# Will this change to a Trainium2 kernel pass its check?

The kernel runs 3 model parts in a row (whispd, granmoe, helium) on the 8 cores of one Trainium2 chip. It is written with Tile and Bass and kept as a source tree under src/, which a build step joins into one file. The check builds it, runs it in the instruction-level simulator with the race detector on, and compares the outputs with a reference. The source before the change passes.

## The change

~~~diff
--- a/src/common/stream.py
+++ b/src/common/stream.py
@@ -1,7 +1,7 @@
 RING = 8
 class Load:
-    def __init__(self, name, dst, src, after=(), ahead=RING):
-        self.name, self.dst, self.src, self.after, self.ahead = name, dst, src, after, ahead
+    def __init__(self, name, dst, src, after=()):
+        self.name, self.dst, self.src, self.after, self.ahead, self.gap = name, dst, src, after, RING, 0
 def slot(k, i):
     return k.sem(f"stream.{i % RING}")
 def complete(k, engine, i):
@@ -14,6 +14,8 @@
             if before >= 0:
                 complete(k, k.sp, before)
         k.sp.dma_start(out=load.dst, in_=load.src).then_inc(slot(k, i), 16)
+        for _ in range(load.gap):
+            k.sp.nop()
 def need(k, engine, index, name):
     complete(k, engine, index[name])
 
--- a/src/granmoe/experts.py
+++ b/src/granmoe/experts.py
@@ -55,11 +55,11 @@
     hidden(k, 0)
     for e in range(1, EXPERTS):
         products(k, e, ORDERS[e][:4], index)
-        if e < 3:
-            fold.matrix(k, e + 1, 0, index)
-        turned(k, e - 1)
-        if e < 3:
-            fold.matrix(k, e + 1, 1, index)
+        for m in (0, 1):
+            if m == 1:
+                turned(k, e - 1)
+            if e == 1:
+                fold.matrix(k, 3, m, index)
         products(k, e, ORDERS[e][4:], index)
         hidden(k, e)
         down(k, e - 1, index)
--- a/src/pace.py
+++ b/src/pace.py
@@ -1,17 +1,11 @@
 STEPS = (
-    ("wco.0", 5, ()),
-    ("wco.3", 3, ()),
-    ("wup.0", 8, (("kv.vals", 6),)),
-    ("wu0.4", 3, ()),
-    ("wd0.2", 8, (("cross.mix_t", 1),)),
-    ("wu1.0", 3, ()),
-    ("wd1.0", 8, (("mlp.part", 2),)),
-    ("wd1.2", 8, (("hand.act", 1), ("hand.dve", 1))),
+    ("wco.0", 5, 3),
+    ("wg0.0", 5, 8),
+    ("k_cache.0", 8, 0),
 )
 def set(loads):
-    steps, ahead = {name: (n, after) for name, n, after in STEPS}, loads[0].ahead
+    steps, (ahead, gap) = {name: (n, gap) for name, n, gap in STEPS}, (loads[0].ahead, 0)
     for load in loads:
-        ahead, after = steps.pop(load.name, (ahead, ()))
-        load.ahead, load.after = ahead, (*after, *load.after)
+        load.ahead, load.gap = ahead, gap = steps.pop(load.name, (ahead, gap))
     assert not steps, steps
 
--- a/src/schedule.py
+++ b/src/schedule.py
@@ -119,6 +119,7 @@
     handover.scatter(k)
     fold.expert(k, 1, index)
     handover.emit(k)
+    fold.expert(k, 2, index)
 def granmoe(k, index):
     cache.zeros(k)
     exchange.blank_elsewhere(k, k.t.y0_rest, k.t.y1, k.t.y2)
~~~

## Review

Nothing has been printed yet beyond the diff, which drops the after waits from the load steps, adds a gap of nops on the SP queue, and moves two fold calls. Which files make up src/?

~~~text
$ wc -l src/*
    1 src/NAME
  206 src/build.py
   35 src/common/arena.py
   35 src/common/consts.py
   22 src/common/context.py
   49 src/common/exchange.py
   15 src/common/kinds.py
    9 src/common/matmul.py
    3 src/common/order.py
   15 src/common/plan.py
   58 src/common/prenorm.py
   14 src/common/routes.py
   15 src/common/softmax.py
   18 src/common/stream.py
    6 src/common/tables.py
    6 src/common/transpose.py
    7 src/common/vectors.py
    3 src/common/warm.py
   40 src/granmoe/combine.py
    9 src/granmoe/config.py
   67 src/granmoe/experts.py
   20 src/granmoe/fold.py
   19 src/granmoe/loads.py
   35 src/granmoe/plan.py
   48 src/granmoe/tokens.py
   53 src/helium/attend.py
   34 src/helium/cache.py
   11 src/helium/config.py
   28 src/helium/loads.py
   29 src/helium/output.py
   48 src/helium/plan.py
   46 src/helium/qkv.py
   28 src/helium/tokens.py
   24 src/main.py
   16 src/pace.py
  160 src/schedule.py
   29 src/whispd/biases.py
   13 src/whispd/config.py
  100 src/whispd/cross_attn.py
   53 src/whispd/cross_kv.py
   24 src/whispd/cross_q.py
   35 src/whispd/handover.py
   45 src/whispd/loads.py
   47 src/whispd/mlp.py
   34 src/whispd/norms.py
   29 src/whispd/out_proj.py
   62 src/whispd/plan.py
   42 src/whispd/qkv.py
   66 src/whispd/self_attn.py
 1811 total
~~~

The diff shows the stream queue losing its after waits at the steps of src/pace.py. How does src/common/stream.py issue a load, and which semaphore guards its slot?

~~~text
$ cat -n src/common/stream.py | sed -n '1,60p'
1	RING = 8
2	class Load:
3	    def __init__(self, name, dst, src, after=(), ahead=RING):
4	        self.name, self.dst, self.src, self.after, self.ahead = name, dst, src, after, ahead
5	def slot(k, i):
6	    return k.sem(f"stream.{i % RING}")
7	def complete(k, engine, i):
8	    engine.wait_ge(slot(k, i), 16 * (i // RING + 1))
9	def issue(k, loads, first=0, end=None):
10	    for i, load in list(enumerate(loads))[first:end]:
11	        for name, count in load.after:
12	            k.sp.wait_ge(k.sem(name), count)
13	        for before in sorted({i - load.ahead, i - RING}):
14	            if before >= 0:
15	                complete(k, k.sp, before)
16	        k.sp.dma_start(out=load.dst, in_=load.src).then_inc(slot(k, i), 16)
17	def need(k, engine, index, name):
18	    complete(k, engine, index[name])
~~~

The diff adds fold.expert(k, 2, index) after handover.emit in src/schedule.py. In which order does that file place loads, folds and the other phases?

~~~text
$ cat -n src/schedule.py | sed -n '1,80p'
1	from src import pace
2	from src.common import consts, exchange, stream, tables, vectors, warm
3	from src.common.order import wait
4	from src.granmoe import combine, experts, fold
5	from src.granmoe import loads as granmoe_loads
6	from src.granmoe import tokens as granmoe_tokens
7	from src.helium import attend, cache, output
8	from src.helium import loads as helium_loads
9	from src.helium import qkv as helium_qkv
10	from src.helium import tokens as helium_tokens
11	from src.whispd import biases, cross_attn, cross_kv, cross_q, handover, loads, mlp, norms, out_proj, qkv, self_attn
12	NORM = 28
13	def emit(k):
14	    every = loads.weights(k) + granmoe_loads.weights(k) + helium_loads.caches(k) + helium_loads.weights(k)
15	    pace.set(every)
16	    index = {load.name: i for i, load in enumerate(every)}
17	    enter(k, every)
18	    whispd(k, index)
19	    granmoe(k, index)
20	    helium(k, index)
21	    settle(k)
22	def enter(k, every):
23	    stream.issue(k, every, 0, 1)
24	    vectors.fetch(k, k.sp, "gain", loads.group(k, "gain"))
25	    stream.issue(k, every, 1)
26	    tables.logs(k)
27	    k.locate()
28	    vectors.fetch(k, k.pool, "keys", loads.group(k, "keys"))
29	    consts.emit(k)
30	    consts.below_keys(k, 0, 3)
31	    vectors.fetch(k, k.pool, "values", loads.group(k, "values"))
32	    vectors.fetch(k, k.pool, "out", loads.below_x(k))
33	    exchange.meet(k)
34	    for name in ("cross", "mlp"):
35	        vectors.fetch(k, k.pool, name, loads.group(k, name))
36	    vectors.fetch(k, k.pool, "granmoe", granmoe_loads.vectors(k))
37	    vectors.fetch(k, k.pool, "helium", helium_loads.vectors(k))
38	def whispd(k, index):
39	    self_attention(k, index)
40	    cross_attention(k, index)
41	    feed_forward(k, index)
42	def self_attention(k, index):
43	    t = k.t
44	    wait(k, k.pe, ("consts.pool", 1), ("consts.dve", 2))
45	    warm.spin(k, 30, bank=3)
46	    norms.statistics(k, index)
47	    norms.normalize(k)
48	    cross_kv.turned(k, 0, index)
49	    cross_kv.lifted(k, 0)
50	    norms.first_gains(k)
51	    qkv.seed(k)
52	    biases.keys(k)
53	    norms.turn_in(k)
54	    cross_kv.product_keys(k, 0, index)
55	    cross_kv.keys_copied(k, 0)
56	    consts.below_keys(k, 3, 8)
57	    cross_kv.product_values(k, 0, index)
58	    cross_kv.values_copied(k, 0)
59	    qkv.queries(k, index)
60	    qkv.keys(k, index)
61	    cross_kv.turned(k, 1, index)
62	    cross_kv.lifted(k, 1)
63	    self_attn.scores(k)
64	    self_attn.maxima(k)
65	    consts.below_keys(k, 8, 12)
66	    qkv.values(k, index)
67	    self_attn.rows(k)
68	    biases.values(k)
69	    self_attn.shift(k)
70	    self_attn.mix(k)
71	    cross_kv.product_keys(k, 1, index)
72	    self_attn.turned(k)
73	    cross_kv.keys_copied(k, 1)
74	    out_proj.gather(k, "heads", t.mix_t, t.mix_all, ("self.dve", 7))
75	    source_tiles(k, index)
76	    out_proj.project(k, "heads", index, "wo", t.mix_all)
77	def source_tiles(k, index):
78	    for i in range(1, 6):
79	        if i < 5:
80	            cross_kv.turned(k, i + 1, index)
~~~

The diff gives the order: fold 1, handover.emit, fold 2, then the granmoe phase. What does fold.py write, and on which engines?

~~~text
$ cat -n src/granmoe/fold.py | sed -n '1,20p'
1	from src.common.kinds import ADD, FN, MUL
2	from src.common.order import wait
3	from src.common.stream import need
4	from src.granmoe.loads import block
5	REPEAT = 6
6	def matrix(k, e, m, index):
7	    t, w = k.t, ("wg", "wu")[m]
8	    rows = getattr(t, f"{w}{e}")
9	    need(k, k.act, index, f"{w}{e}.{block(REPEAT)}")
10	    need(k, k.dve, index, f"{w}{e}.{block(0)}")
11	    for c in (0, 1):
12	        n = 4 * e + 2 * m + c
13	        gain = lambda slot: t.moe_gain[:, slot : slot + 1]
14	        wait(k, k.act, ("moe.fd", max(n - 1, 0)), ("moe.gain", 1))
15	        k.act.activation(out=t.repeat[:, n % 2, :], in_=rows[:, REPEAT + c, :], func=FN.Copy, scale=gain(REPEAT + c)).then_inc(k.sem("moe.fa"), 1)
16	        wait(k, k.dve, ("moe.fa", n + 1), ("moe.gain", 1))
17	        k.dve.scalar_tensor_tensor(out=rows[:, c, :], in0=rows[:, c, :], scalar=gain(c), in1=t.repeat[:, n % 2, :], op0=MUL, op1=ADD).then_inc(k.sem("moe.fd"), 1)
18	def expert(k, e, index):
19	    for m in (0, 1):
20	        matrix(k, e, m, index)
~~~

The move of fold 2 and fold 3 changes the order in experts.py. Which PSUM tiles, copies and counts do the expert loops of that file use?

~~~text
$ cat -n src/granmoe/experts.py | sed -n '1,67p'
1	from src.common import exchange
2	from src.common.kinds import FN, MUL
3	from src.common.matmul import chain
4	from src.common.order import wait
5	from src.common.stream import need
6	from src.common.transpose import turn
7	from src.granmoe import fold, tokens
8	from src.granmoe.config import EXPERTS
9	from src.granmoe.loads import block
10	ORDERS = (tokens.ORDER, *((2, 3, 4, 5, 0, 1),) * (EXPERTS - 1))
11	def products(k, e, slots, index):
12	    t, ring, order = k.t, e % 2, ORDERS[e]
13	    seen = {(w, block(slot)) for w in ("wg", "wu") for slot in order[: order.index(slots[0])]}
14	    for slot in slots:
15	        if e == 0:
16	            wait(k, k.pe, ("mlp.act", 2), ("mlp.part", 2))
17	            tokens.ready(k, k.pe, slot)
18	        if slot == 0:
19	            wait(k, k.pe, ("moe.fd", 4 * e + 4))
20	        for w, bank, done, used in (("wg", 4, "moe.g", "moe.silu"), ("wu", 6, "moe.u", "moe.hid")):
21	            if slot == order[0] and e >= 2:
22	                wait(k, k.pe, (used, e - 1))
23	            if (w, block(slot)) not in seen:
24	                need(k, k.pe, index, f"{w}{e}.{block(slot)}")
25	                seen.add((w, block(slot)))
26	            last = k.pe.matmul(k.ps[bank + ring][:, :], lhsT=t.h_m[:, slot, :], rhs=getattr(t, f"{w}{e}")[:, slot, :], start=slot == order[0], stop=slot == order[-1], skip_group_check=True)
27	            if slot == order[-1]:
28	                last.then_inc(k.sem(done), 1)
29	def hidden(k, e):
30	    t, ring = k.t, e % 2
31	    wait(k, k.act, ("moe.g", e + 1), ("moe.hid", max(e - 1, 0)), ("moe.rs", 2))
32	    k.act.activation(out=t.silu[:, ring, :], in_=k.ps[4 + ring][:, :], func=FN.Silu, scale=t.moe_rstd[:, 0:1]).then_inc(k.sem("moe.silu"), 1)
33	    wait(k, k.dve, ("moe.u", e + 1), ("moe.silu", e + 1), ("moe.t", max(e - 1, 0)), ("moe.gated", 1))
34	    k.dve.scalar_tensor_tensor(out=t.hidden[:, ring, :], in0=k.ps[6 + ring][:, :], scalar=t.gated[:, e : e + 1], in1=t.silu[:, ring, :], op0=MUL, op1=MUL).then_inc(k.sem("moe.hid"), 1)
35	def turned(k, e):
36	    t, ring = k.t, e % 2
37	    wait(k, k.pe, ("moe.hid", e + 1), ("moe.hid_t", max(e - 1, 0)))
38	    turn(k.pe, [(k.pb[2 + ring][:, 128 * c : 128 * c + 128], t.hidden[:, ring, c:512:4]) for c in range(4)], t.ident).then_inc(k.sem("moe.t"), 1)
39	    wait(k, k.dve, ("moe.t", e + 1))
40	    if e == 0:
41	        exchange.left(k, k.dve, *((name, exchange.WITHIN) for name in ("slices", "heads", "heads2")))
42	    k.dve.tensor_copy(out=t.hidden_t[:, ring], in_=k.pb[2 + ring][:, 0:512].rearrange("f (c t) -> f c t", c=4)).then_inc(k.sem("moe.hid_t"), 1)
43	def down(k, e, index):
44	    t = k.t
45	    wait(k, k.pe, ("moe.hid_t", e + 1))
46	    for n in (0, 1):
47	        for c in range(4):
48	            if n == 0:
49	                need(k, k.pe, index, f"wd{e}.{c}")
50	            last = chain(k.pe, k.ps[n][:, :], [(t.hidden_t[:, e % 2, c, :], getattr(t, f"wd{e}")[:, c, 512 * n : 512 * n + 512])], opens=e == 0 and c == 0)
51	        if e == EXPERTS - 1:
52	            last.then_inc(k.sem("moe.y"), 1)
53	def emit(k, index):
54	    products(k, 0, ORDERS[0], index)
55	    hidden(k, 0)
56	    for e in range(1, EXPERTS):
57	        products(k, e, ORDERS[e][:4], index)
58	        if e < 3:
59	            fold.matrix(k, e + 1, 0, index)
60	        turned(k, e - 1)
61	        if e < 3:
62	            fold.matrix(k, e + 1, 1, index)
63	        products(k, e, ORDERS[e][4:], index)
64	        hidden(k, e)
65	        down(k, e - 1, index)
66	    turned(k, EXPERTS - 1)
67	    down(k, EXPERTS - 1, index)
~~~

The removed after waits name wup.0, wd0.2, wd1.0 and wd1.2, which likely guard reused SBUF. Where does src/whispd/plan.py place its tiles?

~~~text
$ cat -n src/whispd/plan.py | sed -n '1,62p'
1	from src.common import plan as shared
2	from src.common.arena import lay
3	from src.common.kinds import BF16, F32
4	STREAM, _ = lay("stream", 0, [
5	    ("wq", [128, 6, 192], BF16),
6	    ("wk", [128, 6, 192], BF16),
7	    ("wv", [128, 6, 192], BF16),
8	    ("mem", [128, 6, 768], BF16),
9	    ("wck", [128, 6, 192], BF16),
10	    ("wcv", [128, 6, 192], BF16),
11	    ("wo", [128, 6, 768], BF16),
12	    ("wcq", [128, 6, 192], BF16),
13	    ("wco", [128, 6, 768], BF16),
14	    ("wup", [128, 6, 768], BF16),
15	    ("wdown", [128, 6, 768], BF16),
16	])
17	CONSTS, CONSTS_END = lay("consts", shared.END, [
18	    ("rows", [1, 3456], BF16),
19	    ("gains_in", [128, 36], BF16),
20	    ("gains", [128, 36], F32),
21	    ("k_bias", [128, 2, 3], F32),
22	    ("v_bias", [128, 2, 192], BF16),
23	])
24	STATE, STATE_END = lay("state", 0, [
25	    ("x", [97, 2, 768], BF16),
26	    ("xn", [96, 2, 768], BF16),
27	    ("h_t", [128, 6, 192], BF16),
28	    ("ln_stats", [96, 2, 2, 6], F32),
29	    ("ln_mean", [96, 2, 2], F32),
30	    ("ln_rstd", [96, 2], F32),
31	    ("ln_shift", [96, 1], F32),
32	    ("neg", [96, 3], BF16),
33	    ("neg9", [96, 9], F32),
34	    ("inverse", [96, 3], F32),
35	    ("queries", [128, 3, 96], BF16),
36	    ("keys", [128, 3, 192], BF16),
37	    ("values", [96, 2, 3, 65], BF16),
38	    ("probs", [96, 2, 288], BF16),
39	    ("mixed", [96, 192], BF16),
40	    ("mix_t", [32, 576], BF16),
41	    ("mix_all", [128, 6, 96], BF16),
42	    ("queries_c", [128, 3, 96], BF16),
43	    ("keys_c", [128, 12, 3, 128], BF16),
44	    ("values_c", [128, 12, 208], BF16),
45	    ("mem_t", [128, 2, 6, 128], BF16),
46	    ("mix_t2", [32, 576], BF16),
47	    ("mix_all2", [128, 6, 96], BF16),
48	    ("slices", [96, 768], BF16),
49	    ("y0", [128, 768], BF16),
50	])
51	AT = {name: at for name, _, _, _, at in STATE}
52	OVER_X, _ = lay("state", AT["x"], [("probs_c", [128, 3, 12, 96], BF16)])
53	OVER_PROBS, _ = lay("state", AT["x"], [("quarter_x", [96, 768], F32)])
54	OVER_KEYS, _ = lay("state", AT["keys_c"], [
55	    ("hid_t", [128, 6, 96], BF16),
56	    ("part", [96, 768], BF16),
57	])
58	OWN, OVER_END = lay("state", AT["keys_c"] + 7680, [("own", [24, 768], BF16)])
59	AT |= {name: at for name, _, _, _, at in OVER_KEYS}
60	assert OVER_END <= AT["values_c"]
61	OVER_MEM, _ = lay("state", AT["mem_t"] + 1536, [("y0_rest", [64, 768], BF16)])
62	PLACES = STREAM + CONSTS + STATE + OWN + OVER_MEM + OVER_X + OVER_PROBS + OVER_KEYS
~~~

The expert loads follow those of whispd by line 14 of src/schedule.py. Which after waits do they carry on their own?

~~~text
$ cat -n src/granmoe/loads.py | sed -n '1,19p'
1	from src.common.stream import Load
2	from src.granmoe.config import BLOCKS, EXPERTS
3	def vectors(k):
4	    gain = k.ins["granmoe_g_m"]
5	    rows = [(k.t.moe_gain_in[:, s : s + n], gain[f : f + 128 * n].rearrange("(p c) -> p c", c=n)) for s, f, n in BLOCKS]
6	    return rows + [(k.t.gates[:], k.ins["granmoe_gates"][:, :])]
7	def block(slot):
8	    return slot // 2 * 2
9	def weights(k):
10	    out = []
11	    for e in range(EXPERTS):
12	        for short, name in (("wg", "gate"), ("wu", "up")):
13	            src, dst = k.ins["granmoe_w_" + name], getattr(k.t, f"{short}{e}")
14	            for s, f, n in BLOCKS:
15	                rows = src[e, f : f + 128 * n, :].rearrange("(p c) n -> p c n", c=n)
16	                out += [Load(f"{short}{e}.{s + c}", dst[:, s + c : s + c + 2, :], rows[:, c : c + 2, :]) for c in range(0, n, 2)]
17	        rows, dst = k.ins["granmoe_w_down"][e].rearrange("(p c) n -> p c n", c=4), getattr(k.t, f"wd{e}")
18	        out += [Load(f"wd{e}.{c}", dst[:, c, :], rows[:, c, :]) for c in range(4)]
19	    return out
~~~

The helium loads come last by line 14 of src/schedule.py. Which after waits and targets do the caches and weights have?

~~~text
$ cat -n src/helium/loads.py | sed -n '1,28p'
1	from src.common.stream import Load
2	READ_OUT = (("kv.pv", 6),)
3	READ_OUT2 = (("cq.pe", 1), ("heads2.pe", 2))
4	def vectors(k):
5	    t = k.t
6	    rows = [(t.hel_gain_in[:].rearrange("p (h c) -> p h c", h=2), k.ins["helium_g_a"].rearrange("(h p c) -> p h c", h=2, c=8))]
7	    for out, name in ((t.cos_in, "cos"), (t.sin_in, "sin")):
8	        src = k.ins["helium_" + name].rearrange("o i -> i o")
9	        rows += [(out[odd:128:2, :], src) for odd in (0, 1)]
10	    return rows
11	def caches(k):
12	    out = []
13	    for name in ("k", "v"):
14	        src, dst = k.ins[f"helium_{name}_past"].rearrange("b o s e -> s (b o) e"), getattr(k.t, name + "_cache")
15	        out += [Load(f"{name}_cache.{n}", dst[:, 8 * n : 8 * n + 8, :], src[:, 8 * n : 8 * n + 8, :], READ_OUT) for n in range(3)]
16	    return out
17	def weights(k):
18	    t, out = k.t, []
19	    for name, pieces in (("q", 4), ("k", 2), ("v", 2)):
20	        src = k.ins["helium_w_" + name].rearrange("(h p c) n -> p h c n", h=2, c=8)
21	        dst = getattr(t, f"w{name}_h")[:].rearrange("p (h c) n -> p h c n", h=2)
22	        n = 16 // pieces
23	        for i in range(pieces):
24	            h, c = divmod(n * i, 8)
25	            out.append(Load(f"w{name}_h.{i}", dst[:, h, c : c + n, :], src[:, h, c : c + n, :], READ_OUT))
26	    after, src = (*READ_OUT2, ("x2", 16)), k.ins["helium_w_o"].rearrange("(j p) n -> p j n", p=128)
27	    out += [Load(f"woh.{i}", t.woh[:, 4 * i : 4 * i + 4, :], src[:, 4 * i : 4 * i + 4, :], after) for i in range(4)]
28	    return out
~~~

The helium caches may be loaded onto space that earlier tiles use. Where does src/helium/plan.py place its tiles?

~~~text
$ cat -n src/helium/plan.py | sed -n '1,48p'
1	from src.common.arena import lay
2	from src.common.kinds import BF16, F32
3	from src.granmoe import plan as before
4	from src.whispd import plan as whispd
5	STREAM, _ = lay("stream", 0, [
6	    ("wq_h", [128, 16, 256], BF16),
7	    ("wk_h", [128, 16, 128], BF16),
8	    ("wv_h", [128, 16, 128], BF16),
9	    ("k_cache", [128, 24, 128], BF16),
10	    ("v_cache", [128, 24, 128], BF16),
11	    ("woh", [128, 16, 256], BF16),
12	    ("keys_t", [128, 24, 130], BF16),
13	    ("q_sparse", [128, 1560], BF16),
14	    ("x2_in", [24, 1024], BF16),
15	    ("x2", [24, 1024], BF16),
16	    ("mix_ht", [128, 2, 24], BF16),
17	    ("mix_hall", [128, 16, 24], BF16),
18	    ("y_t", [128, 2, 24], BF16),
19	    ("y_own", [24, 256], BF16),
20	    ("y2", [24, 8, 256], BF16),
21	])
22	CONSTS, _ = lay("consts", before.CONSTS_END, [
23	    ("hel_gain_in", [128, 16], BF16),
24	    ("hel_gain", [128, 16], F32),
25	    ("cos_in", [128, 1], BF16),
26	    ("sin_in", [128, 1], BF16),
27	    ("turn_by", [128, 4], F32),
28	    ("turned_cos", [128, 128], BF16),
29	    ("turn_all", [128, 128], BF16),
30	])
31	LOW, LOW_END = lay("state", before.LOW_END, [
32	    ("h_h", [128, 16, 24], BF16),
33	    ("squares", [128, 192], BF16),
34	    ("hel_rstd", [128, 24], F32),
35	    ("qk_t", [128, 72], BF16),
36	    ("v_t", [128, 24], BF16),
37	    ("v_new", [24, 128], BF16),
38	    ("hel_max", [64, 1], F32),
39	    ("hel_sum", [64, 1], F32),
40	    ("weights", [64, 129], F32),
41	    ("shares", [64, 129], BF16),
42	    ("shares_t", [128, 24, 2], BF16),
43	    ("newest", [64, 24], BF16),
44	    ("newest_t", [24, 24, 2], BF16),
45	    ("ones_all", [128, 128], BF16),
46	])
47	assert LOW_END <= whispd.AT["keys_c"]
48	PLACES = STREAM + CONSTS + LOW
~~~

The plans give wo the stream bytes 20736 to 29952 and v_cache 22528 to 28672, and besides the slot waits of the stream the cache loads carry kv.pv 6 alone. The removed waits likely also ordered reads of wo. Hazards: that overwrite, fold order blocking, slot counts. Which matmuls read wo and what do they increment in src/whispd/out_proj.py?

~~~text
$ cat -n src/whispd/out_proj.py | sed -n '1,29p'
1	from src.common import exchange
2	from src.common.kinds import ds
3	from src.common.matmul import chain, row
4	from src.common.order import wait
5	from src.common.stream import need
6	from src.whispd.config import B_CO, ROWS
7	HALVES = ((0, 0, 512), (1, 512, 768))
8	def seed_x(k, index):
9	    need(k, k.pe, index, "x")
10	    wait(k, k.pe, ("vec.out", 32), ("consts.pool", 4), ("bias.dve", 3), ("kv.keys", 4))
11	    x = k.t.x[:].rearrange("q p d -> q (p d)")
12	    for bank, lo, hi in HALVES:
13	        chain(k.pe, k.ps[bank][0:ROWS, 0 : hi - lo], [(k.t.seat[:], x[:, ds(k.at.pe_half + lo, hi - lo)])], opens=True)
14	def seed_bias(k):
15	    wait(k, k.pe, ("vec.mlp", 80), ("ln_c.dve", 5), ("ln_c.act", 3))
16	    for bank, lo, hi in HALVES:
17	        row(k.pe, k.ps[bank][0:ROWS, 0 : hi - lo], k.t.ones[0:1, 0:96], k.t.rows[0:1, B_CO + lo : B_CO + hi])
18	def gather(k, name, src, out, after):
19	    wait(k, k.pool, after)
20	    exchange.within_half(k, name, lambda g, member: (out[32 * g : 32 * g + 32].rearrange("p j q -> p (j q)"), src[:]))
21	def project(k, name, index, weights, mixed):
22	    w = getattr(k.t, weights)
23	    for i in range(6):
24	        need(k, k.pe, index, f"{weights}.{i}")
25	    exchange.landed(k, k.pe, name, exchange.WITHIN)
26	    for bank, lo, hi in HALVES:
27	        chain(k.pe, k.ps[bank][0:ROWS, 0 : hi - lo], [(mixed[:, j, :], w[:, j, lo:hi]) for j in range(6)]).then_inc(k.sem(name + ".pe"), 1)
28	def residual(k, name):
29	    return [(k.ps[bank][0:ROWS, 0 : hi - lo], lo, [(name + ".pe", bank + 1)]) for bank, lo, hi in HALVES]
~~~

Lines 75 to 76 of src/schedule.py put the reads of wo after source_tiles. Where on its engine does src/whispd/cross_kv.py increment kv.pv, and is the sixth increment before the reads of wo?

~~~text
$ cat -n src/whispd/cross_kv.py | sed -n '1,53p'
1	from src.common import exchange
2	from src.common.matmul import chain
3	from src.common.order import wait
4	from src.common.stream import need
5	from src.common.transpose import turn
6	from src.whispd import biases
7	from src.whispd.config import E, HEADS, WIDE
8	from src.whispd.qkv import pair_and_third
9	OWN = 6
10	PIECES = ((0, 4), (4, 6))
11	KEYS = (6, 0, 6, 5, 6, 5)
12	VALUES = (0, 2, 3, 2, 3, 2)
13	def values(t, i):
14	    return t.values_c[:, i, 0 : HEADS * WIDE].rearrange("p (h e) -> p h e", h=HEADS)
15	def turned(k, i, index):
16	    t = k.t
17	    need(k, k.pe, index, f"mem.{(0, 1, 1, 3, 3, 3)[i]}")
18	    wait(k, k.pe, ("kv.mem_t", i))
19	    turn(k.pe, [(k.pb[7][:, c * 128 : c * 128 + 128], t.mem[:, i, c:768:6]) for c in range(6)], t.ident).then_inc(k.sem("kv.turned"), 1)
20	def lifted(k, i):
21	    t = k.t
22	    wait(k, k.act, ("kv.turned", i + 1), ("kv.pv", max(i - 1, 0)))
23	    k.act.copy(out=t.mem_t[:, i % 2], in_=k.pb[7][:, 0:768].rearrange("p (c r) -> p c r", c=6)).then_inc(k.sem("kv.mem_t"), 1)
24	def product_keys(k, i, index):
25	    t, ps, mem_t = k.t, k.ps[KEYS[i]], k.t.mem_t[:, i % 2]
26	    if i == 0:
27	        need(k, k.pe, index, "wck.0")
28	        wait(k, k.pe, ("bias.dve", 2))
29	    wait(k, k.pe, ("kv.keys", max(2 * i - 2, 0)), ("kv.mem_t", i + 1))
30	    for n, (out, cols) in enumerate(pair_and_third(ps, 128)):
31	        last = chain(k.pe, out, [(t.wck[:, c, cols], mem_t[:, c, :]) for c in range(6)], opens=n == 0)
32	    last.then_inc(k.sem("kv.pk"), 1)
33	def product_values(k, i, index):
34	    t, mem_t = k.t, k.t.mem_t[:, i % 2]
35	    if i == 0:
36	        need(k, k.pe, index, "wcv.0")
37	    wait(k, k.pe, ("kv.vals", max(i - 1, 0)), ("kv.mem_t", i + 1))
38	    chain(k.pe, k.ps[VALUES[i]][:, 0:192], [(mem_t[:, c, :], t.wcv[:, c, :]) for c in range(6)], opens=True).then_inc(k.sem("kv.pv"), 1)
39	def keys_copied(k, i):
40	    wait(k, k.dve, ("kv.pk", i + 1), ("bias.dve", 2))
41	    biases.keys_out(k, k.t.keys_c[0:E, i], k.ps[KEYS[i]], 0, 128, k.sem("kv.keys"))
42	def values_copied(k, i):
43	    wait(k, k.act, ("kv.pv", i + 1))
44	    by_head = k.ps[VALUES[i]][:, 0:192].rearrange("r (h e) -> r h e", h=HEADS)
45	    k.act.copy(out=values(k.t, i)[:, :, 0:E], in_=by_head).then_inc(k.sem("kv.vals"), 1)
46	def piece(k, n):
47	    t, (lo, hi) = k.t, PIECES[n]
48	    wait(k, k.pool, ("kv.keys", 2 * hi), ("kv.vals", hi))
49	    flat = lambda ap: ap.rearrange("p i h e -> p (i h e)")
50	    exchange.across_halves(k, f"kv.in{n}", [
51	        (flat(t.keys_c[0:E, OWN + lo : OWN + hi]), flat(t.keys_c[0:E, lo:hi])),
52	        tuple(t.values_c[:, a + lo : a + hi].rearrange("p i w -> p (i w)") for a in (OWN, 0)),
53	    ])
~~~

The kv.pv count of six is reached before wo is read, so that count does not cover the reads. Could another wait order them, as set out by src/whispd/cross_attn.py around the first step and cross.mix_t?

~~~text
$ cat -n src/whispd/cross_attn.py | sed -n '34,100p'
34	def row_copy(k, h):
35	    k.act.wait_ge(k.sem("cross.r"), h + 1)
36	    k.act.copy(out=k.t.queries_c[E : E + 1, h, :], in_=k.ps[4][E : E + 1, h * 96 : h * 96 + 96]).then_inc(k.sem("cross.row"), 1)
37	def shifted(k, h, j):
38	    t, u = k.t, ROUNDS * h + j
39	    bank = k.ps[SHIFTED[u % 2]]
40	    wait(k, k.pe, ("cross.exp", u - 1) if u >= 2 else ("kv.vals", 6))
41	    wait(k, k.pe, ("cross.row", h + 1))
42	    for i in range(4):
43	        last = k.pe.matmul(bank[:, i * 96 : i * 96 + 96], lhsT=t.keys_c[:, 4 * j + i, h, :], rhs=t.queries_c[:, h, :], start=i == 0, stop=True, skip_group_check=True)
44	    last.then_inc(k.sem("cross.st"), 1)
45	    k.act.wait_ge(k.sem("cross.st"), u + 1)
46	    out = t.probs_c[:, h, 4 * j : 4 * j + 4, :]
47	    softmax.weights(k.act, out, bank[:, 0:384].rearrange("r (i q) -> r i q", i=4), SCALE).then_inc(k.sem("cross.exp"), 1)
48	def _mixed(k, h):
49	    return k.ps[3 if h == HEADS - 1 else 6][0:ROWS, h * WIDE : h * WIDE + WIDE]
50	def mix(k, h):
51	    t = k.t
52	    for i in range(TILES):
53	        if i % 4 == 0:
54	            wait(k, k.pe, ("cross.exp", ROUNDS * h + i // 4 + 1))
55	        last = chain(k.pe, _mixed(k, h), [(t.probs_c[:, h, i, :], values(t, i)[:, h, :])], opens=h in (0, HEADS - 1) and i == 0)
56	    if h > 0:
57	        last.then_inc(k.sem("cross.pv"), 1)
58	def emit(k, beside):
59	    for n in range(4):
60	        scores(k, n)
61	        if n == 1:
62	            beside()
63	        if n > 1:
64	            warm.spin(k, 4, bank=6)
65	    max_row(k, 0)
66	    row_copy(k, 0)
67	    scores(k, 4)
68	    shifted(k, 0, 0)
69	    scores(k, 5)
70	    shifted(k, 0, 1)
71	    shifted(k, 0, 2)
72	    scores(k, 6)
73	    max_row(k, 1)
74	    row_copy(k, 1)
75	    scores(k, 7)
76	    shifted(k, 1, 0)
77	    scores(k, 8)
78	    mix(k, 0)
79	    shifted(k, 1, 1)
80	    shifted(k, 1, 2)
81	    max_row(k, 2)
82	    row_copy(k, 2)
83	    mix(k, 1)
84	    for j in range(ROUNDS):
85	        shifted(k, 2, j)
86	    mix(k, 2)
87	def finish(k):
88	    t, d = k.t, k.sem("cross.div")
89	    by_head = lambda ap: ap.rearrange("q (h e) -> q h e", h=HEADS)
90	    two, one = slice(0, HEADS - 1), slice(HEADS - 1, HEADS)
91	    bias, at = t.v_bias[0:ROWS, 0, :], 0
92	    for n, (some, bank) in enumerate(((two, 6), (one, 3))):
93	        wait(k, k.dve, ("cross.pv", n + 1))
94	        mixed = by_head(k.ps[bank][0:ROWS, 0 : HEADS * WIDE])[:, some, :]
95	        softmax.divide(k.dve, by_head(t.mixed[:])[:, some, :], mixed, t.inverse[:, some], d, at, bias[:, E * some.start : E * some.stop])
96	        at += 1 + some.stop - some.start
97	    wait(k, k.pe, ("cross.div", at))
98	    turn(k.pe, [(k.pb[2][0:32, j * 96 : j * 96 + 96], t.mixed[:, j:192:6]) for j in range(6)], t.ident).then_inc(k.sem("cross.turned"), 1)
99	    wait(k, k.dve, ("cross.turned", 1))
100	    k.dve.tensor_copy(out=t.mix_t2[:], in_=k.pb[2][0:32, 0:576]).then_inc(k.sem("cross.mix_t"), 1)
~~~

In cross_attn.py DVE raises cross.mix_t after PE's cross.turned, and src/schedule.py (lines 39, 40 and 76) places cross attention after the reads of wo, so it was a covering wait.

## Verdict

1. src/pace.py loses its SP waits, among them cross.mix_t 1, mlp.part 2 and hand.act/hand.dve 1. Slot waits and each load's own after remain; nops order nothing.
2. Stream offsets: six tensors of 2304 or 9216 bytes before wo (wq, wk, wv, mem, wck, wcv) sum to 3*2304+9216+2*2304 = 20736; wo ends at 29952. Before k_cache lie 8192+4096+4096 = 16384 bytes; it ends at 22528, v_cache at 28672. k_cache.2 starts at 16384+2*2048 = 20480. So k_cache.2 and v_cache.0 to .2 overwrite wo.
3. PE reads wo in out_proj.project "heads" (src/schedule.py line 76), after source_tiles has issued the sixth kv.pv increment (src/whispd/cross_kv.py line 38). Formerly cross.mix_t 1 followed wo's reads through PE order, cross.turned and DVE.
4. Now these loads carry only READ_OUT, kv.pv 6 (src/helium/loads.py lines 2 and 15). Slot waits prove only earlier DMAs. Nothing orders the overwrite after wo's reads: this fires, even if simulated time is late enough. woh is covered by cq.pe 1 and heads2.pe 2; wq_h to wv_h end at 16384, below wo.
5. Folds: the order 1, 2, 3 is kept, so moe.fa, moe.fd and repeat parity match; slot 0 of expert e waits moe.fd 4e+4. The expert loads wait for no consumer, so no cycle was found. Stream slots keep the i-8 wait.
6. Open: the detector's full rule was not read; an unordered overwrite is likely reported. Step 4 weighs most.

Forecast: data race.

## The check

~~~text
tile_stack_whispd_granmoe_helium.py: 47 modules, 1650 lines
E   concourse.bass_interp.WorkerRaceCondition: Worker process crashed during simulation: 3 (exit code 1), 8 (exit code 1)
E   Worker 3 raised bass_rust.RaceCondition: Single-core race (core 2)
E   READ(timed_kernel/wo_111) without proper synchronization with prior op WRITE(timed_kernel/k_cache_186) that updates stream.4 to 176, but this READ only waited on stream.4 >= 32. The prior op is SDMA packets on HWDGE queue of SP (qSPDynamicHW) engines 0,1,2,3,4,5,6,7,8,9,10,11,12,13,14,15 (#86 on engine 0).
E   Prior Instruction I-891 :  SP DMACopy wait:S[stream.4]>=160 out=[dt.bfloat16@timed_kernel/k_cache_186_set+2048:[[3072, 128], [128, 8], [1, 128]]] in=[dt.bfloat16@helium_k_past_set+262144:[[128, 128], [16384, 8], [1, 128]]] queue=qSPDynamicHW mode=Copy oob_is_err=True cce_op=AluOpType.bypass single_packet=False ant_dge_precooked=True  update:S[stream.4]+=16 layer=timed_kernel
E   Current Instruction I-7122 :  PE Matmult wait:S[heads]>=32 out=[dt.float32@banks_set:[[4096, 96], [1, 512]]] in=[dt.bfloat16@timed_kernel/wo_111_set:[[4608, 128], [1, 512]], dt.bfloat16@timed_kernel/mix_all_137_set:[[576, 128], [1, 96]]] start_tensor_calc=False stop_tensor_calc=False tile_size=(128, 128) tile_position=(0, 0)  layer=timed_kernel
E   Prior WRITE AP: PhysicalAccessPattern(ap=[[3072, 128], [128, 8], [1, 128]], offset=2048, dtype=dt.bfloat16, dynamic_ap_info=None, memref='timed_kernel/k_cache_186', memsetref='timed_kernel/k_cache_186_set', shape_register=None, bass_ap=None)
E   Current READ AP: PhysicalAccessPattern(ap=[[4608, 128], [1, 512]], offset=0, dtype=dt.bfloat16, dynamic_ap_info=None, memref='timed_kernel/wo_111', memsetref='timed_kernel/wo_111_set', shape_register=None, bass_ap=None)
E   Shadow view of prior WRITE:504
E   Shadow view of current READ:521
E   Prior Instruction Traceback:
E     File "test_sim_stack_whispd_granmoe_helium.py", line 1161, in test_tile_stack_whispd_granmoe_helium
E       _rtest()
E     File "test_sim_stack_whispd_granmoe_helium.py", line 867, in test_tile_stack_whispd_granmoe_helium
E       _ret = tile_stack_whispd_granmoe_helium_kernel(tc, ins, outs)
E     File "src/main.py:19, in tile_stack_whispd_granmoe_helium_kernel
E       schedule__emit(k)
E     File "src/schedule.py:17, in schedule__emit
E       schedule__enter(k, every)
E     File "src/schedule.py:25, in schedule__enter
E       common_stream__issue(k, every, 1)
E     File "src/common/stream.py:16, in common_stream__issue
E       k.sp.dma_start(out=load.dst, in_=load.src).then_inc(common_stream__slot(k, i), 16)
E   Current Instruction Traceback:
E     File "test_sim_stack_whispd_granmoe_helium.py", line 1161, in test_tile_stack_whispd_granmoe_helium
E       _rtest()
E     File "test_sim_stack_whispd_granmoe_helium.py", line 867, in test_tile_stack_whispd_granmoe_helium
E       _ret = tile_stack_whispd_granmoe_helium_kernel(tc, ins, outs)
E     File "src/main.py:19, in tile_stack_whispd_granmoe_helium_kernel
E       schedule__emit(k)
E     File "src/schedule.py:18, in schedule__emit
E       schedule__whispd(k, index)
E     File "src/schedule.py:39, in schedule__whispd
E       schedule__self_attention(k, index)
E     File "src/schedule.py:76, in schedule__self_attention
E       whispd_out_proj__project(k, "heads", index, "wo", t.mix_all)
E     File "src/whispd/out_proj.py:27, in whispd_out_proj__project
E       common_matmul__chain(k.pe, k.ps[bank][0:whispd_config__ROWS, 0 : hi - lo], [(mixed[:, j, :], w[:, j, lo:hi]) for j in range(6)]).then_inc(k.sem(name + ".pe"), 1)
E     File "src/common/matmul.py:4, in common_matmul__chain
E       last = pe.matmul(out, lhsT=lhs_t, rhs=rhs, start=opens and i == 0, stop=i == len(pairs) - 1, skip_group_check=True)
E   caused by RuntimeError: in instruction I-7122: OpDebugInfo(OpDebugInfoData { op_name: None, tensorizer_id: None, filename: Some("tile_stack_whispd_granmoe_helium.py"), lineno: Some(238), bass_funcname: Some("common_matmul__chain"), kernel_name: Some("test_tile_stack_whispd_granmoe_helium:timed_kernel"), 
E   (The other workers' errors are in this exception's `raised`, and on stderr.)
1 failed
~~~

## Finding the cause

The check reports the race: PE reads wo after the SP load k_cache.2 wrote it, as the overlap said. Does src/helium/cache.py write tiles over wco or wup on engines that relied on the removed SP waits?

~~~text
$ cat -n src/helium/cache.py | sed -n '1,34p'
1	from src.common.kinds import ADD, FREE, MUL
2	from src.common.order import wait
3	from src.common.stream import need
4	from src.common.transpose import turn
5	from src.helium.config import E
6	GROUP = 8
7	def zeros(k):
8	    wait(k, k.pool, ("mlp.down", 2))
9	    for i, (tensor, value) in enumerate(((k.t.q_sparse, 0.0), (k.t.ones_all, 1.0))):
10	        wait(k, k.pool, ("cache.zero", i))
11	        k.pool.memset(tensor[:], value).then_inc(k.sem("cache.zero"), 1)
12	def rotation(k):
13	    t, dve, d = k.t, k.dve, k.sem("rot.dve")
14	    even, odd = slice(0, 127, 2), slice(1, 128, 2)
15	    wait(k, dve, ("vec.helium", 80))
16	    dve.tensor_copy(out=t.hel_gain[:], in_=t.hel_gain_in[:]).then_inc(d, 1)
17	    dve.tensor_reduce(out=t.turn_by[:, 0:1], in_=t.ident[:, even], axis=FREE, op=ADD).then_inc(d, 1)
18	    dve.tensor_copy(out=t.turn_by[:, 3:4], in_=t.cos_in[:]).then_inc(d, 1)
19	    dve.wait_ge(d, 3)
20	    dve.tensor_scalar(out=t.turn_by[:, 1:2], in0=t.turn_by[:, 0:1], scalar1=2.0, scalar2=-1.0, op0=MUL, op1=ADD).then_inc(d, 1)
21	    dve.wait_ge(d, 4)
22	    dve.tensor_tensor(out=t.turn_by[:, 2:3], in0=t.turn_by[:, 1:2], in1=t.sin_in[:], op=MUL).then_inc(d, 1)
23	    dve.tensor_scalar(out=t.turned_cos[:], in0=t.ident[:], scalar1=t.turn_by[:, 3:4], scalar2=None, op0=MUL).then_inc(d, 1)
24	    dve.wait_ge(d, 6)
25	    for out, src in ((even, odd), (odd, even)):
26	        dve.scalar_tensor_tensor(out=t.turn_all[:, out], in0=t.ident[:, src], scalar=t.turn_by[:, 2:3], in1=t.turned_cos[:, out], op0=MUL, op1=ADD).then_inc(d, 1)
27	def keys(k, n, index):
28	    t, bank = k.t, k.pb[5 + n]
29	    need(k, k.pe, index, f"k_cache.{n}")
30	    turn(k.pe, [(bank[:, E * i : E * i + E], t.k_cache[:, GROUP * n + i, :]) for i in range(GROUP)], t.ident).then_inc(k.sem("cache.turned"), 1)
31	    engine = k.act if n == 1 else k.dve
32	    wait(k, engine, ("cache.turned", n + 1), ("mlp.down", 2))
33	    copy = engine.copy if n == 1 else engine.tensor_copy
34	    copy(out=t.keys_t[:, GROUP * n : GROUP * n + GROUP, 0:E], in_=bank[:, :].rearrange("e (b s) -> e b s", b=GROUP)).then_inc(k.sem("cache.copied" if n == 1 else "cache.copied_dve"), 1)
~~~

The helium plan puts x2_in and x2 over the bytes of wup. Which waits stand before their arrival in src/granmoe/combine.py, and do any of them come from the stream?

~~~text
$ cat -n src/granmoe/combine.py | sed -n '1,40p'
1	from src.common import exchange
2	from src.common.kinds import ADD, MUL
3	from src.common.matmul import chain
4	from src.common.order import wait
5	from src.granmoe.config import FACTOR
6	def part(k):
7	    t = k.t
8	    for n in (0, 1):
9	        wait(k, k.dve, ("moe.y", n + 1), ("moe.eighth", 2))
10	        cols = slice(512 * n, 512 * n + 512)
11	        k.dve.scalar_tensor_tensor(out=t.part_m[:, cols], in0=k.ps[n][:, :], scalar=FACTOR, in1=t.eighth[:, cols], op0=MUL, op1=ADD).then_inc(k.sem("moe.part"), 1)
12	def scatter_helium(k):
13	    wait(k, k.pool, ("moe.part", 2))
14	    exchange.scatter(k, "x2_in", k.t.x2_in[:], k.t.part_m[1:49:2, :], "R (S i) c -> S (R i) c")
15	def gather_helium(k):
16	    t = k.t
17	    exchange.landed(k, k.pe, "x2_in")
18	    wait(k, k.pe, ("moe.part", 2))
19	    for n in (0, 1):
20	        chain(k.pe, k.ps[n][0:3, :], [(t.fold3[:], t.x2_in[:, 512 * n : 512 * n + 512])], opens=True).then_inc(k.sem("x2.pe"), 1)
21	    wait(k, k.act, ("x2.pe", 1))
22	    k.act.copy(out=t.x2_own[:, 0:512], in_=k.ps[0][0:3, :]).then_inc(k.sem("x2.act"), 1)
23	    wait(k, k.dve, ("x2.pe", 2))
24	    k.dve.tensor_copy(out=t.x2_own[:, 512:1024], in_=k.ps[1][0:3, :]).then_inc(k.sem("x2.dve"), 1)
25	    wait(k, k.pool, ("x2.act", 1), ("x2.dve", 1))
26	    exchange.gather(k, "x2", t.x2[:], t.x2_own[:], "R i c -> S (R i) c")
27	def scattered(k):
28	    exchange.landed(k, k.pool, "x2")
29	    exchange.scatter(k, "y1_in", k.t.y1_in[:], k.t.part_m[:], "R (S i) c -> S (R i) c")
30	def output(k):
31	    t = k.t
32	    exchange.landed(k, k.pe, "y1_in")
33	    wait(k, k.pe, ("x2.act", 1), ("x2.dve", 1))
34	    for n in (0, 1):
35	        chain(k.pe, k.ps[n][0:16, :], [(t.fold16[:], t.y1_in[:, 512 * n : 512 * n + 512])], opens=True).then_inc(k.sem("y1.pe"), 1)
36	    for n in (0, 1):
37	        wait(k, k.act, ("y1.pe", n + 1))
38	        k.act.copy(out=t.y1_own[:, 512 * n : 512 * n + 512], in_=k.ps[n][0:16, :]).then_inc(k.sem("y1.act"), 1)
39	    wait(k, k.pool, ("y1.act", 2))
40	    exchange.to_root(k, "y1", lambda rank: (t.y1[16 * rank : 16 * rank + 16], t.y1_own[:]))
~~~

The error names a read of wo that is not synchronized with the write of k_cache.2. Which waits and semaphores do the reads of wup and wdown in src/whispd/mlp.py carry, since later tiles lie on them?

~~~text
$ cat -n src/whispd/mlp.py | sed -n '1,47p'
1	from src.common import exchange
2	from src.common.kinds import ADD, FN
3	from src.common.matmul import chain, row
4	from src.common.order import wait
5	from src.common.prenorm import ORDER, ready
6	from src.common.stream import need
7	from src.whispd.config import B_DOWN, B_UP, ROWS
8	from src.whispd.out_proj import HALVES
9	def seed(k):
10	    t = k.t
11	    for m in range(6):
12	        row(k.pe, _hidden(k, m), t.rows[0:1, B_UP + 128 * m : B_UP + 128 * m + 128], t.ones[0:1, 0:96], opens=m % 3 == 0)
13	    for bank, lo, hi in HALVES:
14	        row(k.pe, k.ps[6 + bank][0:ROWS, 0 : hi - lo], t.quarter[0:1, 0:96], t.rows[0:1, B_DOWN + lo : B_DOWN + hi], opens=True)
15	def _hidden(k, m):
16	    return k.ps[4 + m // 3][:, m % 3 * 96 : m % 3 * 96 + 96]
17	def up(k, index):
18	    t = k.t
19	    for i in range(6):
20	        need(k, k.pe, index, f"wup.{i}")
21	    for m in range(6):
22	        for c in ORDER:
23	            if m == 0:
24	                ready(k, k.pe, "ln_m", c)
25	            last = chain(k.pe, _hidden(k, m), [(t.wup[:, c, 128 * m : 128 * m + 128], t.h_t[:, c, 0:96])])
26	        if m % 3 == 2:
27	            last.then_inc(k.sem("mlp.up"), 1)
28	    exchange.left(k, k.act, *((f"kv.in{n}", 2 * exchange.EACH) for n in (0, 1)))
29	    for i in range(2):
30	        wait(k, k.act, ("mlp.up", i + 1))
31	        k.act.activation(out=t.hid_t[:, 3 * i : 3 * i + 3, :], in_=k.ps[4 + i][:, 0:288].rearrange("f (m q) -> f m q", m=3), func=FN.Gelu_apprx_tanh).then_inc(k.sem("mlp.act"), 1)
32	def quarter(k):
33	    wait(k, k.act, ("ln_m.dve", 5), ("ln_m.act", 3))
34	    for bank, lo, hi in HALVES:
35	        k.act.mul(k.t.quarter_x[:, lo:hi], k.ps[bank][0:ROWS, 0 : hi - lo], 0.25).then_inc(k.sem("mlp.quarter"), 1)
36	def down(k, index):
37	    t = k.t
38	    for i in range(6):
39	        need(k, k.pe, index, f"wdown.{i}")
40	    for bank, lo, hi in HALVES:
41	        for m in range(6):
42	            wait(k, k.pe, ("mlp.act", m // 3 + 1))
43	            last = chain(k.pe, k.ps[6 + bank][0:ROWS, 0 : hi - lo], [(t.hid_t[:, m, :], t.wdown[:, m, lo:hi])])
44	        last.then_inc(k.sem("mlp.down"), 1)
45	    for bank, lo, hi in HALVES:
46	        wait(k, k.dve, ("mlp.down", bank + 1), ("mlp.quarter", bank + 1))
47	        k.dve.tensor_tensor(out=t.part[:, lo:hi], in0=k.ps[6 + bank][0:ROWS, 0 : hi - lo], in1=t.quarter_x[:, lo:hi], op=ADD).then_inc(k.sem("mlp.part"), 1)
~~~

src/helium/cache.py guards keys_t and q_sparse with mlp.down 2, which the down chains in src/whispd/mlp.py raise, and combine.py sends x2_in after moe.part 2; none of those waits is on the stream. Does a wait on heads.pe before the cache loads cure the race on wo?

Worker 3 reports a READ of wo by the PE matmul of out_proj.project "heads" (src/whispd/out_proj.py line 27) that follows the WRITE of k_cache at element offset 2048, which is k_cache.2, without synchronization. k_cache.2 starts at stream byte 16384+2*2048 = 20480 and is 8*128*2 = 2048 bytes long, ending at 22528, while wo starts at 20736. The load waits for kv.pv 6, raised in source_tiles before project reads wo (src/schedule.py lines 75 and 76). The change removed the cross.mix_t 1 wait of wd0.2 from src/pace.py, which had held SP, and so each later load, behind the reads of wo. SP thus overwrote wo before PE had read it. v_cache lies over wo as well.

~~~diff
--- a/src/helium/loads.py
+++ b/src/helium/loads.py
@@ -1,5 +1,5 @@
 from src.common.stream import Load
-READ_OUT = (("kv.pv", 6),)
+READ_OUT = (("kv.pv", 6), ("heads.pe", 2))
 READ_OUT2 = (("cq.pe", 1), ("heads2.pe", 2))
 def vectors(k):
     t = k.t
~~~

The cache loads now wait for both halves of the heads projection, which are the reads of wo, while the expert loads stay free of such waits. The race on wo is likely gone and no cycle is likely, since heads.pe depends on earlier loads. The check likely passes.

~~~text
tile_stack_whispd_granmoe_helium.py: 47 modules, 1650 lines
Relative error of output 0 in the simulator: 4.685e-03
Relative error of output 1 in the simulator: 5.063e-03
Relative error of output 2 in the simulator: 6.052e-03
1 passed
~~~

## Why

In the stream region, k_cache.2 overlaps the start of wo and v_cache lies within wo. The cache loads carried kv.pv 6 as their own wait, and PE issues the sixth kv.pv increment in source_tiles, before out_proj.project reads wo. The old src/pace.py also held SP for cross.mix_t 1 at wd0.2, an earlier load; the change dropped that wait. The first run raised a RaceCondition on worker 3: PE read wo after the SP write of k_cache.2. With heads.pe 2 added to READ_OUT the check passed, folds and nops kept. No run restored a dropped wait singly. In these runs kv.pv 6 as the only consumer wait left the cache loads unordered against the reads of wo; an SP wait for a count raised by or after those reads, placed before the first load over wo, held.

Read before the verdict: src/common/stream.py:1-60, src/schedule.py:1-80, src/granmoe/fold.py:1-20, src/granmoe/experts.py:1-67, src/whispd/plan.py:1-62, src/granmoe/loads.py:1-19, src/helium/loads.py:1-28, src/helium/plan.py:1-48, src/whispd/out_proj.py:1-29, src/whispd/cross_kv.py:1-53, src/whispd/cross_attn.py:34-100.
